# Will this change to a Trainium2 kernel pass its check?

The kernel runs 3 model parts in a row (dinov, qwen, clip) on the 8 cores of one Trainium2 chip. It is written with Tile and Bass and kept as a source tree under src/, which a build step joins into one file. The check builds it, runs it in the instruction-level simulator with the race detector on, and compares the outputs with a reference. The source before the change passes.

## The change

~~~diff
--- a/src/common/norm.py
+++ b/src/common/norm.py
@@ -41,16 +41,12 @@
     scale, *rest = np.polyfit(nodes, nodes**-0.5, 4)
     return float(magic), float(scale), [float(c / scale) for c in reversed(rest)]
 RSQRT_MAGIC, RSQRT_SCALE, RSQRT_COEFFICIENTS = _polynomial()
+RSQRT_SCALE = 1.0
 def rsqrt(nc, v, scratch):
-    y, r, p = (scratch(name) for name in "yrp")
-    a0, a1, a2, a3 = RSQRT_COEFFICIENTS
-    nc.vector.tensor_scalar(y.bitcast(I32), v.bitcast(I32), -0.5, RSQRT_MAGIC, op0=ALU.mult, op1=ALU.add)
-    nc.vector.tensor_tensor(r, y, y, op=ALU.mult)
-    nc.vector.tensor_tensor(r, r, v, op=ALU.mult)
-    nc.vector.scalar_tensor_tensor(p, r, a3, r, op0=ALU.add, op1=ALU.mult)
-    for a in (a2, a1):
-        nc.vector.scalar_tensor_tensor(p, p, a, r, op0=ALU.add, op1=ALU.mult)
-    nc.vector.scalar_tensor_tensor(y, p, a0, y, op0=ALU.add, op1=ALU.mult)
+    y = scratch("y")
+    h = scratch("r")
+    nc.gpsimd.memset(h, -0.5)
+    nc.gpsimd.tensor_tensor(y, v, h, op=ALU.pow)
     return y
 def mean_plus_eps(nc, out, total, count, eps):
     return nc.vector.tensor_scalar(out, total, 1.0 / count, eps, op0=ALU.mult, op1=ALU.add)
~~~

## Review

The diff rewrites rsqrt in src/common/norm.py and sets RSQRT_SCALE to 1.0 after _polynomial has run. Starting from those two names: which files call rsqrt, pass a scratch function, or read RSQRT_SCALE, RSQRT_MAGIC or RSQRT_COEFFICIENTS?

~~~text
$ grep -rnE 'rsqrt|RSQRT|_polynomial' src
src/qwen/first.py:4:from src.common.norm import by_feature, rsqrt_by_exp
src/qwen/first.py:28:        rsqrt_by_exp(nc, self.r[:], total[:], log[:], k.eps[0:PAIR], 1.0 / D)
src/qwen/project.py:4:from src.common.norm import by_feature, by_token, feature_sums, mean_plus_eps, rsqrt, rsqrt_by_exp, RSQRT_SCALE
src/qwen/project.py:39:        rstd = rsqrt(nc, mean, scratch)
src/qwen/project.py:41:        by_token(nc, self.out, self.xg[:], rstd, RSQRT_SCALE)
src/qwen/project.py:52:        rsqrt_by_exp(k.nc, k.late[:], self.ps[:], log[:], k.eps[:], 1.0 / D)
src/common/norm.py:15:def rsqrt_by_exp(nc, out, total, log, eps, scale=1.0):
src/common/norm.py:34:def _polynomial():
src/common/norm.py:43:RSQRT_MAGIC, RSQRT_SCALE, RSQRT_COEFFICIENTS = _polynomial()
src/common/norm.py:44:def rsqrt(nc, v, scratch):
src/common/norm.py:46:    a0, a1, a2, a3 = RSQRT_COEFFICIENTS
src/common/norm.py:47:    nc.vector.tensor_scalar(y.bitcast(I32), v.bitcast(I32), -0.5, RSQRT_MAGIC, op0=ALU.mult, op1=ALU.add)
src/clip/first.py:4:from src.common.norm import normalize_rows, row_moments, rsqrt
src/clip/first.py:33:    rstd = rsqrt(nc, var[0:n, :], lambda name: k.scratch(f"fn_{name}", f32(P, 1))[0:n, :])
src/clip/norm.py:5:from src.common.norm import by_feature, by_token, centre, feature_sums, mean_plus_eps, rsqrt, RSQRT_SCALE
src/clip/norm.py:31:    rstd = rsqrt(nc, var[:], lambda name: k.scratch(f"rs_{name}", f32(P, no))[:])
src/clip/norm.py:36:    by_token(nc, cg[:], cg[:], rstd, RSQRT_SCALE)
src/clip/constants.py:7:from src.common.norm import RSQRT_SCALE
src/clip/constants.py:58:    nc.vector.tensor_scalar(cols[:, 0], raw[:, 0], RSQRT_SCALE, None, op0=ALU.mult)
src/dinov/ln1.py:5:from src.common.norm import normalize_rows, row_moments, rsqrt_by_exp
src/dinov/ln1.py:75:        rsqrt_by_exp(self.k.nc, rstd, self.mv[0 : self.n, 1:2], rstd, self.k.eps[0 : self.n])
src/dinov/oproj.py:4:from src.common.norm import by_feature, by_token, centre, feature_sums, rsqrt_by_exp
src/dinov/oproj.py:105:    rsqrt_by_exp(nc, rstd[:], st[:, TG : 2 * TG], rstd[:], k.eps[:], 1.0 / D)
~~~

The grep shows three callers of rsqrt (src/qwen/project.py:39, src/clip/first.py:33, src/clip/norm.py:31) and three uses of RSQRT_SCALE (src/qwen/project.py:41, src/clip/norm.py:36, src/clip/constants.py:58). From the diff's file: what do by_token, normalize_rows, the old rsqrt and its polynomial compute, and is the scale folded elsewhere?

~~~text
$ cat -n src/common/norm.py | sed -n '1,80p'
1	import numpy as np
2	from src.common.basics import ACTF, ALU, I32, repeat
3	from src.common.compute import accumulate
4	def row_moments(nc, rows, stats, mv, width, pieces=None):
5	    count = rows.shape[1] // width
6	    pieces = range(count) if pieces is None else pieces
7	    for i in pieces:
8	        nc.vector.bn_stats(out=stats[:, i, :], in_=rows[:, i * width : (i + 1) * width])
9	    if count - 1 in pieces:
10	        nc.vector.bn_aggr(out=mv, in_=stats[:, 0:count])
11	def normalize_rows(nc, out, rows, mv, rstd):
12	    return nc.vector.tensor_scalar(
13	        out=out, in0=rows, scalar1=mv[:, 0:1], scalar2=rstd, op0=ALU.subtract, op1=ALU.mult
14	    )
15	def rsqrt_by_exp(nc, out, total, log, eps, scale=1.0):
16	    nc.scalar.activation(log, total, ACTF.Ln, bias=eps, scale=scale)
17	    return nc.scalar.activation(out, log, ACTF.Exp, scale=-0.5)
18	def feature_sums(nc, ones, out, values, tiles=None):
19	    count = values.shape[1]
20	    first, end = tiles or (0, count)
21	    pairs = ((ones, values[:, m, :]) for m in range(first, end))
22	    return accumulate(nc, out, pairs, start=first == 0, stop=end == count)
23	def centre(nc, out, sums, x, width):
24	    return nc.vector.scalar_tensor_tensor(
25	        out=out, in0=repeat(sums, 1, x.shape[1]), scalar=-1.0 / width, in1=x, op0=ALU.mult, op1=ALU.add
26	    )
27	def by_feature(engine, out, x, vector, op):
28	    return engine.tensor_tensor(out=out, in0=x, in1=repeat(vector, 2, x.shape[2]), op=op)
29	def by_token(nc, out, x, row, scale=None):
30	    row = repeat(row, 1, x.shape[1])
31	    if scale is None:
32	        return nc.vector.tensor_tensor(out=out, in0=x, in1=row, op=ALU.mult)
33	    return nc.vector.scalar_tensor_tensor(out=out, in0=row, scalar=scale, in1=x, op0=ALU.mult, op1=ALU.mult)
34	def _polynomial():
35	    magic = 0x5F37642F
36	    v = np.exp2(np.linspace(0, 2, 20001)[:-1]).astype(np.float32)
37	    y0 = (magic - v.view(np.int32) // 2).astype(np.int32).view(np.float32).astype(np.float64)
38	    r = v.astype(np.float64) * y0 * y0
39	    mid, half = (r.max() + r.min()) / 2, (r.max() - r.min()) / 2
40	    nodes = mid + half * np.cos(np.pi * (np.arange(5) + 0.5) / 5)
41	    scale, *rest = np.polyfit(nodes, nodes**-0.5, 4)
42	    return float(magic), float(scale), [float(c / scale) for c in reversed(rest)]
43	RSQRT_MAGIC, RSQRT_SCALE, RSQRT_COEFFICIENTS = _polynomial()
44	def rsqrt(nc, v, scratch):
45	    y, r, p = (scratch(name) for name in "yrp")
46	    a0, a1, a2, a3 = RSQRT_COEFFICIENTS
47	    nc.vector.tensor_scalar(y.bitcast(I32), v.bitcast(I32), -0.5, RSQRT_MAGIC, op0=ALU.mult, op1=ALU.add)
48	    nc.vector.tensor_tensor(r, y, y, op=ALU.mult)
49	    nc.vector.tensor_tensor(r, r, v, op=ALU.mult)
50	    nc.vector.scalar_tensor_tensor(p, r, a3, r, op0=ALU.add, op1=ALU.mult)
51	    for a in (a2, a1):
52	        nc.vector.scalar_tensor_tensor(p, p, a, r, op0=ALU.add, op1=ALU.mult)
53	    nc.vector.scalar_tensor_tensor(y, p, a0, y, op0=ALU.add, op1=ALU.mult)
54	    return y
55	def mean_plus_eps(nc, out, total, count, eps):
56	    return nc.vector.tensor_scalar(out, total, 1.0 / count, eps, op0=ALU.mult, op1=ALU.add)
~~~

Lines 41-53 show the old y is the reciprocal square root divided by RSQRT_SCALE, and by_token at line 33 multiplies the scale back; with 1.0 and a true root that agrees. Following the caller at src/qwen/project.py:39: is mean in SBUF or PSUM, what memory does scratch give, and do y and r overlap live data?

~~~text
$ cat -n src/qwen/project.py | sed -n '1,70p'
1	from src.common.arena import bf16, f32
2	from src.common.basics import ACTF, ALU, AXIS, P, repeat
3	from src.common.compute import accumulate
4	from src.common.norm import by_feature, by_token, feature_sums, mean_plus_eps, rsqrt, rsqrt_by_exp, RSQRT_SCALE
5	from src.qwen.config import D, EPS, HALF, HEADS, KT, OCOLS, OWN, PAIR
6	class Norm:
7	    def __init__(self, k, x, gain, layer, out, tag, urgent=False):
8	        self.k, self.x, self.out, self.tag = k, x, out, tag
9	        self.urgent, self.part = urgent, {}
10	        self.gain = lambda m0, m1: k.vector(gain, layer)[:, m0:m1]
11	    def squares(self, m0=0, m1=KT):
12	        k, nc, xt = self.k, self.k.nc, self.k.xt[self.x]
13	        if m0 == 0:
14	            self.sq = k.work1.tile(bf16(P, KT, OWN), name=f"sq_{self.tag}", tag="sq")
15	            self.xg = k.work1.tile(f32(P, KT, OWN), name=f"xg_{self.tag}", tag="xg")
16	        nc.scalar.activation(self.sq[:, m0:m1, :], xt[:, m0:m1, :], ACTF.Square)
17	        by_feature(nc.vector, self.xg[:, m0:m1, :], xt[:, m0:m1, :], self.gain(m0, m1), ALU.mult)
18	        if self.urgent:
19	            return
20	        self.part[m0] = part = k.small.tile(bf16(P, OWN), name="sq_sum", tag="sq_sum")
21	        with nc.allow_low_precision("rounded once per partition, like the squares"):
22	            nc.vector.tensor_reduce(
23	                part[:], self.sq[:, m0:m1, :].rearrange("p m t -> p t m"), axis=AXIS.X, op=ALU.add
24	            )
25	    def sums(self, m0=0, m1=KT):
26	        k, nc = self.k, self.k.nc
27	        if m0 == 0:
28	            self.ps = k.banks.take(f32(P, OWN), f"ps_n_{self.tag}", late=True)
29	        if self.urgent:
30	            feature_sums(nc, k.ones[:], self.ps[:], self.sq, (m0, m1))
31	        else:
32	            accumulate(nc, self.ps[:], [(k.ones[:], self.part[m0][:])], start=m0 == 0, stop=m1 == KT)
33	    def scale(self):
34	        k, nc = self.k, self.k.nc
35	        scratch = lambda name: k.small.tile(f32(P, OWN), name=f"rs_{name}_{self.tag}", tag=f"rs_{name}", bufs=1)[:]
36	        mean = scratch("v")
37	        mean_plus_eps(nc, mean, self.ps[:], D, EPS)
38	        k.banks.give(self.ps)
39	        rstd = rsqrt(nc, mean, scratch)
40	        k.exchange.settle(k.hs)
41	        by_token(nc, self.out, self.xg[:], rstd, RSQRT_SCALE)
42	class LateNorm(Norm):
43	    def squares(self, m0=0, m1=KT):
44	        k, nc, xt = self.k, self.k.nc, self.k.xt[self.x]
45	        if m0 == 0:
46	            self.sq = k.work1.tile(bf16(P, KT, OWN), name=f"sq_{self.tag}", tag="sq")
47	        by_feature(nc.vector, self.out[:, m0:m1, :], xt[:, m0:m1, :], self.gain(m0, m1), ALU.mult)
48	        nc.scalar.activation(self.sq[:, m0:m1, :], xt[:, m0:m1, :], ACTF.Square)
49	    def scale(self):
50	        k = self.k
51	        log = k.small.tile(f32(P, OWN), name="late_ln", tag="n_r")
52	        rsqrt_by_exp(k.nc, k.late[:], self.ps[:], log[:], k.eps[:], 1.0 / D)
53	        k.banks.give(self.ps)
54	        k.exchange.gather("late", k.late_all[:], k.late[:])
55	class Projections:
56	    def __init__(self, k, layer, x):
57	        self.k, self.layer, self.x = k, layer, x
58	        self.kv = k.kv[:, x]
59	        self.q_src, self.q_rope = [None, None], [None, None]
60	        self.parts = x + 1
61	        self.s, self.sm, self.pr, self.pp, self.pt = {}, {}, {}, {}, None
62	        flat = k.hp[:, x].rearrange("p b m t -> p b (m t)")
63	        self.h_own, self.h_peer = flat[:, 0, :], flat[:, 1, :]
64	        if layer:
65	            self.norm = Norm(
66	                k, x, "g_a", layer, k.hp[:, x, 0], f"a{layer}{x}", urgent=True
67	            )
68	    def swap_h(self):
69	        self.k.exchange.swap("h", (self.h_peer, self.h_own))
70	    def _project(self, name, m, ps):
~~~

The grep also named src/clip/norm.py:31 as a caller whose scratch lambda gives f32(P, no) tiles, and line 36 as a user of RSQRT_SCALE. Is var there in SBUF or PSUM, which engine reads rstd, and does anything else use the rs_ tiles?

~~~text
$ cat -n src/clip/norm.py | sed -n '1,60p'
1	from concourse import bass
2	from src.common.arena import bf16, f32
3	from src.common.basics import ACTF, ALU, P
4	from src.common.compute import add_up
5	from src.common.norm import by_feature, by_token, centre, feature_sums, mean_plus_eps, rsqrt, RSQRT_SCALE
6	from src.common.planner import act, Cost, dve, mm
7	from src.clip.config import DIM, EPS, GROUP, MT
8	from src.clip.constants import TABLE_OF
9	def sums(k, values, no):
10	    ps = k.bank("t", f32(P, no))
11	    feature_sums(k.nc, k.ones[:], ps[:], values)
12	    return ps
13	def layer_norm(k, ch, l, which):
14	    nc, no = k.nc, ch.own
15	    cols = MT * no
16	    x, h = k.t[f"x_{ch.name}"], k.t[f"h{'am'[which]}_{ch.name}"]
17	    gain, bias = k.vector(("g_a", "g_m")[which], l), k.vector(("b_a", "b_m")[which], l)
18	    yield Cost(("act", act(cols)), ("pe", 0.35), join=True, bank="t", rank=1)
19	    xb = k.scratch("ln_x", bf16(P, MT, no))
20	    nc.scalar.copy(xb[:], x[:])
21	    ps = sums(k, xb, no)
22	    yield Cost(("dve", dve(cols * 1.2)), ("act", act(cols)), join=True, rank=1)
23	    c = k.scratch("ln_c", f32(P, MT, no))
24	    centre(nc, c[:], ps[:], x[:], DIM)
25	    sq = k.scratch("ln_sq", bf16(P, MT, no))
26	    nc.scalar.activation(sq[:], c[:], ACTF.Square)
27	    yield Cost(("pe", 0.35), ("dve", 8 * dve(no, 0.14)), join=True, bank="t", rank=1)
28	    ps = sums(k, sq, no)
29	    var = k.scratch("ln_var", f32(P, no))
30	    mean_plus_eps(nc, var[:], ps[:], DIM, EPS)
31	    rstd = rsqrt(nc, var[:], lambda name: k.scratch(f"rs_{name}", f32(P, no))[:])
32	    yield Cost(("pool", 0.1 + cols / 500), rank=1)
33	    cg = k.scratch("ln_cg", f32(P, MT, no))
34	    by_feature(nc.gpsimd, cg[:], c[:], gain, ALU.mult)
35	    yield Cost(("dve", 2 * dve(cols * 1.1)), join=True, rank=1)
36	    by_token(nc, cg[:], cg[:], rstd, RSQRT_SCALE)
37	    k.exchange.settle(kind=("h", ch.name))
38	    own = h[:, bass.ds(k.rank_dve, 1), :, :].rearrange("p o m t -> p (o m) t")
39	    k.mark = by_feature(nc.vector, own, cg[:], bias, ALU.add)
40	def add_bias(k, ch, l, name):
41	    yield Cost(("pool", 0.1 + MT * ch.own / 500), join=True, rank=4, needs=[("cols", TABLE_OF[name])])
42	    x = k.t[f"x_{ch.name}"]
43	    by_feature(k.nc.gpsimd, x[:], x[:], k.vector(name, l), ALU.add)
44	def reduce_partials(k, ch, which, arrival):
45	    nc, cols = k.nc, MT * ch.own
46	    yield Cost(("pe", mm(cols)), bank="t", keep=True, rank=1)
47	    x, part, recv = k.t[f"x_{ch.name}"], k.t[f"part_{ch.name}"], k.t[f"recv{which}_{ch.name}"]
48	    ps = k.bank("t", f32(P, MT, ch.own))
49	    own = part[:, bass.ds(k.rank_pe, 1), :, :].rearrange("p o m t -> p (o m) t")
50	    add_up(nc, k.ident[:], ps[:], [own], stop=False)
51	    yield Cost(("pe", mm(cols, GROUP - 1)), ("dve", dve(cols)), join=True, free=True, needs=[arrival], rank=1)
52	    add_up(nc, k.ident[:], ps[:], (recv[:, j] for j in range(GROUP - 1)), start=False)
53	    nc.vector.tensor_tensor(x[:], x[:], ps[:], op=ALU.add)
~~~

The grep also named src/clip/constants.py:58, where RSQRT_SCALE multiplies raw[:, 0] into cols[:, 0]. Which gain does that column hold, in which order is it used, and does the new value 1.0 match the uncorrected rstd from src/clip/first.py:33?

~~~text
$ cat -n src/clip/constants.py | sed -n '20,80p'
20	        nc.vector.tensor_copy(pick[:], k.ident[0:n, bass.ds(rank * (n // GROUP), n // GROUP)])
21	    nc.vector.memset(k.t["mask_run"][:, 0:256], 0.0)
22	def load_masks(k):
23	    m128, m64 = causal_masks()
24	    both = np.concatenate([m128, np.concatenate([m64, m64], 1)], 2)
25	    load_of_core(k, "masks", both, k.t["mask_run"][:, 256 : 512 + P], die_of)
26	TABLES = (("g_a", "b_a"), ("b_o", "b_q01", "b_k01", "b_qk4", "b_v01", "b_v4"), ("g_m", "b_m", "b_up", "b_down"))
27	TABLE_OF = {name: i for i, names in enumerate(TABLES) for name in names}
28	def load_vectors(k, table, engine):
29	    last = lambda name: k.ins[name][:, 256:320]
30	    odd = {"b_qk4": ("b_q", "b_k"), "b_v4": ("b_v", "b_v")}
31	    def vector(name):
32	        if name in odd:
33	            lower, upper = odd[name]
34	            return Vector(name, 1, LAYERS, (slice(0, HD), last(lower)), (slice(HD, P), last(upper)))
35	        if name.endswith("01"):
36	            return Vector(name, 2, LAYERS, rows_of(k.ins[name[:-2]], slice(0, 256)))
37	        return Vector(name, MT, LAYERS, rows_of(k.ins[name]))
38	    segment = k.segment("loads")
39	    k.vector.add(VectorTable(f"vec{table}", segment, [vector(name) for name in TABLES[table]])).load(engine)
40	def spread_vectors(k, table):
41	    vectors = next(t for t in k.vector.tables if t.name == f"vec{table}")
42	    vectors.turn(k.nc, k.ident, k.bank("t", bf16(P, vectors.rows.shape[0])))
43	    vectors.make_columns(k.segment("keep"))
44	    vectors.keep(k.nc)
45	    if table == 1:
46	        bias = k.vector("b_qk4", n=LAYERS, rows=slice(HD, P))
47	        k.nc.vector.tensor_copy(k.tile("b_k4", f32(HD, LAYERS))[:], bias)
48	def spread_rest(k):
49	    for table, use in ((1, 1), (2, 2), (0, 2)):
50	        yield Cost(("pe", 0.2), ("dve", 0.25), bank="t", rank=6, needs=[("vec", use)], sets=("cols", table))
51	        spread_vectors(k, table)
52	def load_first_gains(k, engine):
53	    raw = k.tile("first_raw", bf16(P, 2, MT), "loads")
54	    for i, name in enumerate(("g_a", "b_a")):
55	        engine.dma_start(out=raw[:, i, :], in_=k.ins[name][0].rearrange("(p m) -> p m", m=MT))
56	def spread_first_gains(k):
57	    nc, raw, cols = k.nc, k.t["first_raw"], k.tile("first_cols", f32(P, 2, MT), "loads")
58	    nc.vector.tensor_scalar(cols[:, 0], raw[:, 0], RSQRT_SCALE, None, op0=ALU.mult)
59	    nc.vector.tensor_copy(cols[:, 1], raw[:, 1])
~~~

The grep named src/clip/first.py:33 as the third caller, with slices var[0:n, :] and fn_ scratch tiles of f32(P, 1). Does the scratch tile stay valid for the partial rows, where is var written, and where is the gain applied?

~~~text
$ cat -n src/clip/first.py | sed -n '1,60p'
1	from src.common.arena import bf16, f32
2	from src.common.basics import ACTF, ALU, P
3	from src.common.compute import turn
4	from src.common.norm import normalize_rows, row_moments, rsqrt
5	from src.common.planner import act, Cost
6	from src.clip.config import CHUNKS, DIM, EPS, GROUP, MT
7	def make_startup_tile(k):
8	    k.tile("startup", bf16(P, len(CHUNKS), DIM), "start")
9	def first_residual(k, ch):
10	    nc, no = k.nc, ch.own
11	    yield Cost(
12	        ("pe", 0.4), ("act", act(MT * no)), bank="t", rank=6, needs=[("rows", ch.name)],
13	        sets=("residual", ch.name),
14	    )
15	    ps = k.bank("t", f32(P, MT, no))
16	    pick = k.t[f"pick{ch.n}"][:]
17	    for m in range(MT):
18	        nc.tensor.matmul(ps[:, m, :], k.t[f"rows_{ch.name}"][:, m * P : (m + 1) * P], pick, start=True, stop=True)
19	    x = k.tile(f"x_{ch.name}", f32(P, MT, no))
20	    nc.scalar.copy(x[:], ps[:])
21	def first_norm(k, ch):
22	    nc, n = k.nc, ch.n
23	    rows = k.t[f"rows_{ch.name}"]
24	    gain, bias = k.t["first_cols"][:, 0], k.t["first_cols"][:, 1]
25	    yield Cost(("dve", 1.8), ("dve", 1.6), ("dve", 0.5), needs=[("rows", ch.name)], rank=4)
26	    h = k.tile(f"h0_{ch.name}", bf16(P, GROUP, MT, ch.own), slot=f"part_{ch.name}")
27	    stats = k.scratch("fn_stats", f32(P, 4, 6))
28	    mv = k.scratch("fn_mv", f32(P, 2))
29	    row_moments(nc, rows, stats[0:n], mv[0:n], 320)
30	    var = k.scratch("fn_var", f32(P, 1))
31	    nc.vector.tensor_scalar(var[0:n, :], mv[0:n, 1:2], EPS, None, op0=ALU.add)
32	    xn = k.t["startup"][:, ch.index, :]
33	    rstd = rsqrt(nc, var[0:n, :], lambda name: k.scratch(f"fn_{name}", f32(P, 1))[0:n, :])
34	    normalize_rows(nc, xn[0:n, :], rows, mv[0:n], rstd)
35	    for m in range(MT):
36	        last = {"sets": ("normed", ch.name)} if m == MT - 1 else {}
37	        on_act = m % 3 == 1 if ch is CHUNKS[0] else m % 3
38	        yield Cost(("pe", 0.1), (("act", 0.4) if on_act else ("dve", 0.25)), join=m == 0, bank="mm", rank=4, **last)
39	        ps = k.bank("mm", bf16(P, n))
40	        turn(nc, k.ident, [(ps[:], xn[0:n, m : m + MT * (P - 1) + 1 : MT])])
41	        dst, src = h[:, :, m, :], ps[:].rearrange("p (r t) -> p r t", r=GROUP)
42	        if on_act:
43	            nc.scalar.activation(dst, src, ACTF.Identity, bias=bias[:, m : m + 1], scale=gain[:, m : m + 1])
44	        else:
45	            k.mark = nc.vector.tensor_scalar(
46	                dst, src, gain[:, m : m + 1], bias[:, m : m + 1], op0=ALU.mult, op1=ALU.add
47	            )
~~~

These four files settle the scale: mean and var are scratch tiles of f32, and each RSQRT_SCALE use pairs with a rsqrt result, constants.py:58 with first.py:33. From the diff's gpsimd tensor_tensor with ALU.pow: does the library or its docs restrict pow by engine or operand form?

~~~text
$ grep -rnE '\bpow\b' lib/concourse
(library or docs, not printed)
~~~

Settle stands between rsqrt and by_token at project.py:40 and after by_token at clip/norm.py:37, and rsqrt now adds work to the gpsimd queue. From the diff's gpsimd and these settle calls: which other lines of src use gpsimd, settle, or wait on the pool engine, and could its queue hold a wait ahead of the root?

~~~text
$ grep -rnE 'gpsimd|def settle|def scratch|Pool' src
src/qwen/project.py:102:        self.k.nc.gpsimd.tensor_tensor(out, cs[:, 0], cs[:, 1], op=ALU.add)
src/qwen/constants.py:45:    nc.gpsimd.memset(k.ones32[:], 1.0)
src/qwen/constants.py:72:    nc.gpsimd.memset(k.mask[:, :, 0:CHUNK], 0.0)
src/qwen/constants.py:75:        nc.gpsimd.tensor_copy(m, repeat(k.blk[:, v, :], 2, OWN))
src/qwen/constants.py:76:        nc.gpsimd.tensor_tensor(
src/qwen/gate.py:47:            k.nc.gpsimd.tensor_copy(
src/common/constants.py:13:        self.nc.gpsimd.tensor_copy(self.ident[:], ident_f[:])
src/common/constants.py:25:    nc.gpsimd.memset(tile[:], 0.0)
src/common/constants.py:27:        nc.gpsimd.affine_select(
src/common/exchange.py:42:    def settle(self, *tiles, kind=None, left=0):
src/common/exchange.py:57:        for arm in self.tc.SwitchCoreId([ENG.Pool], n=ARMS) if uneven else ():
src/common/exchange.py:71:        local = self._local(kind, [self.nc.gpsimd.remote_dma_broadcast_local_sem_inc] * N_CORES, [src])
src/common/exchange.py:89:        for arm in self.tc.SwitchCoreId([ENG.Pool], n=ARMS):
src/common/exchange.py:101:        for arm in self.tc.SwitchCoreId([ENG.Pool], n=ARMS):
src/common/exchange.py:128:        for arm in self.tc.SwitchCoreId([ENG.Pool, ENG.SP], n=ARMS):
src/clip/norm.py:34:    by_feature(nc.gpsimd, cg[:], c[:], gain, ALU.mult)
src/clip/norm.py:43:    by_feature(k.nc.gpsimd, x[:], x[:], k.vector(name, l), ALU.add)
src/clip/config.py:43:    def scratch(self, name, kind):
src/clip/project.py:11:        k.nc.gpsimd.memset(k.t[f"kown_{ch.name}"][HD:P, 2, :], 0.0)
src/clip/project.py:12:        k.nc.gpsimd.memset(k.t[f"mix_{ch.name}"][HD:P, 2, :], 0.0)
src/clip/project.py:31:    k.nc.gpsimd.tensor_copy(hv[:].rearrange("p m (r t) -> p m r t", r=GROUP), src)
src/clip/weights.py:31:    k.nc.gpsimd.memset(k.tile("w_o", bf16(P, 3, DIM), "w_att")[HD:P, 2, :], 0.0)
src/dinov/stages.py:31:    k.nc.gpsimd.memset(k.mix_exact[:], 0.0)
src/dinov/stages.py:32:    k.nc.gpsimd.memset(k.v[:, :, :, E:VW], 1.0)
src/dinov/ln1.py:19:        nc.gpsimd.dma_start(out=k.bias_row[:, i, :], in_=ins[name][:].rearrange("(o n) -> o n", o=1))
src/dinov/ln1.py:38:    k.vectors.load(k.nc.gpsimd)
~~~

In lib, alu_op_type.py:57 lists pow among the operations and numerics/gpsimd.py:55 says that it exists on the Pool engine alone, so the engine choice fits. The src grep lists settle at src/common/exchange.py:42 and Pool arms at 57, 89, 101 and 128. What does settle order against, and which waits can Pool hold ahead of the root?

~~~text
$ cat -n src/common/exchange.py | sed -n '20,99p'
20	        self.tc, self.nc = tc, tc.nc
21	        self._block = contextlib.ExitStack()
22	        self.cc = None
23	    def open(self, landing, kinds, reads, alternate=False):
24	        self.close()
25	        landing = [t if isinstance(t, bass.AP) else t[:] for t in landing]
26	        block = self.tc.collective(
27	            replica_groups=EVERYONE, shared_outs=landing, sems=kinds + reads, alternate_barrier_sems=alternate
28	        )
29	        self.cc = self._block.enter_context(block)
30	        self._arrival_sems, self._read_sems = list(self.cc.sems[:kinds]), list(self.cc.sems[kinds:])
31	        self._kinds, self._reading, self._due = {}, [], {}
32	    def close(self):
33	        if self.cc is not None:
34	            self.settle()
35	            self._block.close()
36	            self.cc = None
37	    def _arrival(self, kind):
38	        if kind not in self._kinds:
39	            assert self._arrival_sems, f"{kind} is one kind too many, besides {[*self._kinds]}"
40	            self._kinds[kind] = self._arrival_sems.pop(0)
41	        return self._kinds[kind]
42	    def settle(self, *tiles, kind=None, left=0):
43	        names = {t[:].tensor.name for t in tiles}
44	        chosen = [
45	            r for r in self._reading
46	            if (names and any(s.tensor.name in names for s in r.sources)) or (kind is not None and r.kind == kind)
47	        ]
48	        if not tiles and kind is None:
49	            chosen = self._reading[: len(self._reading) - left]
50	        wait = lambda read, core: self.cc.wait_inc(
51	            read.sem, read.counts[core], acquire_for_writing=read.sources, block_collective=True
52	        )
53	        uneven = [r for r in chosen if len(set(r.counts)) > 1]
54	        for read in chosen:
55	            if read not in uneven:
56	                wait(read, 0)
57	        for arm in self.tc.SwitchCoreId([ENG.Pool], n=ARMS) if uneven else ():
58	            for read in uneven:
59	                if read.counts[Here(arm).core]:
60	                    wait(read, Here(arm).core)
61	        self._read_sems += [r.sem for r in chosen]
62	        self._reading = [r for r in self._reading if r not in chosen]
63	    def _local(self, kind, counts, sources):
64	        if not self._read_sems:
65	            self.settle(left=len(self._reading) - 1)
66	        read = _Read(kind, self._read_sems.pop(0), counts, sources)
67	        self._reading.append(read)
68	        return read.sem
69	    def _broadcast(self, kind, dst, src, **pattern):
70	        sem = self._arrival(kind)
71	        local = self._local(kind, [self.nc.gpsimd.remote_dma_broadcast_local_sem_inc] * N_CORES, [src])
72	        inc = self.cc.remote_dma_broadcast_einops(dst, src, remote_sem=sem, local_sem=local, **pattern)
73	        self.cc.wait_inc(sem, inc, acquire=[dst])
74	    def gather(self, kind, dst, src):
75	        self._broadcast(kind, dst, src, repeat="R p f -> S p R f")
76	    def scatter(self, kind, dst, src):
77	        self._broadcast(kind, dst, src, rearrange="R p S f -> S p R f")
78	    def _issue(self, core_here, transfers, sem, local=None):
79	        transfers = [core_here.transfer(mask, pieces, sem) for mask, pieces in transfers]
80	        if transfers:
81	            self.cc.remote_dma_fused(transfers, local_sem=local)
82	        else:
83	            self.cc.wait_entry_barrier(synchronizes=[])
84	    def send(self, kind, transfers, landing, sources, wait=True):
85	        sem, counts = self._arrival(kind), arrivals(transfers)
86	        reads = [sum(engine_count(mask) for mask, _ in transfers(core)) for core in range(N_CORES)]
87	        local = self._local(kind, reads, sources)
88	        own_wait = wait and len(set(counts)) > 1
89	        for arm in self.tc.SwitchCoreId([ENG.Pool], n=ARMS):
90	            here = Here(arm)
91	            self._issue(here, transfers(here.core), sem, local)
92	            if own_wait and counts[here.core]:
93	                self.cc.wait_inc(sem, counts[here.core], acquire=landing)
94	        if wait and not own_wait:
95	            self.cc.wait_inc(sem, counts[0], acquire=landing)
96	        if not wait:
97	            due = self._due.setdefault(kind, [0] * N_CORES)
98	            due[:] = [a + b for a, b in zip(due, counts)]
99	    def arrived(self, kind, landing):
~~~

The same src grep places scratch at src/clip/config.py:43, which supplies the y and r tiles at clip/norm.py:31 and first.py:33. Where are these tiles placed, does a name get a fresh tile or a reused buffer, and what orders reuse once the writer is gpsimd?

~~~text
$ cat -n src/clip/config.py | sed -n '20,80p'
20	    index: int
21	    n: int
22	    row0: int
23	    @property
24	    def own(self) -> int:
25	        return self.n // GROUP
26	    def seen(self):
27	        return CHUNKS[: self.index + 1]
28	CHUNKS = (Chunk("a", 0, 128, 0), Chunk("b", 1, 128, 256), Chunk("c", 2, 64, 512))
29	class Clip(Layer):
30	    name = "clip"
31	    def __init__(self, program, ins, out):
32	        super().__init__(program, ins, out)
33	        self.psum = self.rotations("all")
34	        self.t = {}
35	        self.events = {}
36	        self.marks = []
37	        self.mark = None
38	        self.now = 0.0
39	        self.log = None
40	    def tile(self, name, kind, segment="keep", slot=None):
41	        self.t[name] = self.segment(segment).tile(kind, name, tag=slot)
42	        return self.t[name]
43	    def scratch(self, name, kind):
44	        return self.segment("temp").tile(
45	            kind, name, bufs=TEMP_BUFS.get(name, 2), room=TEMP_ROOM.get(name, 0)
46	        )
47	    def bank(self, tag, kind):
48	        return self.psum.tile(kind, name=f"ps_{tag}", tag=tag)
49	def tile_groups(n, count=MT):
50	    size = 4 if n == P else 5
51	    return [(at, min(size, count - at)) for at in range(0, count, size)]
52	TEMP_ROOM = {
53	    "pt": 2048, "ln_x": 640, "ln_c": 1280, "ln_sq": 640, "ln_var": 128, "rs_y": 128, "rs_r": 128, "rs_p": 128,
54	    "ln_cg": 1280, "x_out": 640,
55	}
56	TEMP_BUFS = {
57	    "probs": 7, "smask": 4, "tanh": 2, "up_z": 2, "rowmax": 8,
58	    "x_out": 3,
59	}
~~~

The pow grep pointed to lib/concourse/numerics/gpsimd.py lines 55 to 64 and 98 for the model of pow. Are there limits on operands (negative, zero, dtype), and what accuracy does the root have for an f32 base with exponent -0.5?

~~~text
$ cat -n lib/concourse/numerics/gpsimd.py | sed -n '50,115p'
(library or docs, not printed)
~~~

Exchange.py:50-60 show settle waits carry block_collective and acquire_for_writing; config.py:43-46 and 52-59 give rs_y and rs_r two buffers each in the segment temp; lib numerics/gpsimd.py:55-64 gives pow within one ulp. Operand limits were not shown, beyond f32 widening. Open hazard: a Pool queue cycle. How does the library order block_collective waits and Pool instructions?

~~~text
$ grep -rnE 'block_collective|acquire_for_writing|program order.*(Pool|gpsimd)|(Pool|gpsimd).*program order' lib/concourse
(library or docs, not printed)
~~~

The grep points to lib/concourse/tile.py:742-806: a block_collective wait executes as a Pool wait, and the later sends, signals and waits of the same collective are not issued before its count is reached. Scheduling of other Pool instructions was not shown, so the queue cycle stays open and is weighed as unlikely. The remaining question for the check: does the changed kernel pass?

## Verdict

1. The change: rsqrt loses its vector chain (src/common/norm.py:45-53) and gains a gpsimd memset and a gpsimd pow; RSQRT_SCALE becomes 1.0.
2. Values: the old y was the root divided by the scale (norm.py:41-42, 53). The grep over src shows the scale applied at project.py:41, clip/norm.py:36 and constants.py:58, the last covering first.py:33 through first_cols gain. Each use imports the name after both assignments, so a true root and 1.0 agree. The bias column is unscaled in both versions.
3. Legality and accuracy: lib numerics/gpsimd.py:55-64 puts pow on Pool alone, within one ulp. Operands are f32 scratch tiles; vector computes mean and var into them first (project.py:37, clip/norm.py:30, first.py:31), so Pool reads no PSUM bank here. EPS keeps the base above zero.
4. Memory: y and r keep their shapes and tags (project.py:35, config.py:43-46, 52-54), and p is dropped. Vector writes v, Pool writes y, vector reads it; Tile likely adds these cross-engine waits. The lines that add them were not read, so a race is open but unlikely.
5. Queue order: tile.py:742-806 makes settle waits Pool instructions. At project.py:39-41 and clip/norm.py:31-37 the root is issued before settle. Whether an earlier Pool wait needs a later root was not read: open, the heaviest risk, judged unlikely because clip/norm.py:34 already places Pool work there.
6. Outcome: likely passes.

Forecast: passes.

## The check

~~~text
tile_stack_dinov_qwen_clip.py: 49 modules, 3754 lines
Relative error of output 0 in the simulator: 2.994e-03
Relative error of output 1 in the simulator: 6.162e-03
Relative error of output 2 in the simulator: 6.220e-03
1 passed
~~~

## What the pass rests on

The check answered that the changed kernel passes, at relative errors of 2.994e-03, 6.162e-03 and 6.220e-03. The buffer choice in the diff is y and h under two names, where src/qwen/project.py:35 gives each tag one buffer. What does the library do when a tag's only slot is taken again while its tile is used later?

~~~text
$ grep -rnE 'waiting for tile slot|after (its )?release|tile slot|was released|bufs=1' lib/concourse/tile.py
(library or docs, not printed)
~~~

The first question concerns Tile's own file; the other side is k.small, which project.py:35 names. From k.small in src/qwen/project.py:35: where is small made, and is it a Tile pool or a wrapper that places tiles itself?

~~~text
$ grep -rnE '\bsmall\b|work1 *=|def tile\(' src
src/qwen/stages.py:25:    k.work1, k.work, k.small = (k.segment(name) for name in ("work1", "work", "small"))
src/qwen/down.py:54:        t = k.small.tile(f32(P, m1 - m0, OWN), name="late_sum", tag="late_sum")
src/qwen/first.py:24:            k.small.tile(f32(PAIR, 1), name=f"{name}{x}", tag=name)
src/qwen/project.py:20:        self.part[m0] = part = k.small.tile(bf16(P, OWN), name="sq_sum", tag="sq_sum")
src/qwen/project.py:35:        scratch = lambda name: k.small.tile(f32(P, OWN), name=f"rs_{name}_{self.tag}", tag=f"rs_{name}", bufs=1)[:]
src/qwen/project.py:51:        log = k.small.tile(f32(P, OWN), name="late_ln", tag="n_r")
src/qwen/attention.py:39:        shift = k.small.tile(f32(P, 1), name="shift", tag="shift")
src/qwen/attention.py:50:        total = k.small.tile(f32(P, 1), name="total", tag="total")
src/qwen/attention.py:58:        inv = k.small.tile(f32(P, 1), name="inv", tag="inv")
src/common/arena.py:33:    def tile(self, kind, name, tag=None, bufs=None, room=0):
src/common/arena.py:48:    def tile(self, kind, name, tag=None):
src/common/memory.py:31:    "small": [(91616, 93792)],
src/common/memory.py:55:BUFS = {"dinov.ln1_chunk": 2, "dinov.gate": 3, "dinov.final": 3, "qwen.work": 2, "qwen.small": 2, "clip.temp": 2}
src/common/memory.py:64:_MLP = "qwen: send hid pt state small work const work1 landing w_first w_second"
src/common/memory.py:70:    "qwen, first attention": "qwen: early_send early_hid early_pt state small work w_att const work1 start junk x_in "
src/clip/config.py:40:    def tile(self, name, kind, segment="keep", slot=None):
~~~

Tile.py lines 1552 and 1599 answered little on slot reuse; the src grep shows k.small is a segment made at src/qwen/stages.py:25, with its tile method at src/common/arena.py:33. Following that method: does a tile with an equal tag and bufs=1 share one slot, and how is the earlier tile released?

~~~text
$ cat -n src/common/arena.py | sed -n '1,75p'
1	from src.common.basics import BANK_BYTES, BF16, F32, I32, PSUM_BANKS
2	from src.common.memory import BANKS, BUFS, check, SEGMENTS
3	ALIGN = 32
4	_SIZES = {BF16: 2, F32: 4, I32: 4}
5	class Kind:
6	    def __init__(self, shape, dtype):
7	        self.shape, self.dtype = list(shape), dtype
8	        self.width = _SIZES[dtype]
9	        for dim in shape[1:]:
10	            self.width *= dim
11	def bf16(*shape):
12	    return Kind(shape, BF16)
13	def f32(*shape):
14	    return Kind(shape, F32)
15	def i32(*shape):
16	    return Kind(shape, I32)
17	class _Slot:
18	    def __init__(self, start, each, bufs):
19	        self.start, self.each, self.bufs, self.turn = start, each, bufs, 0
20	class Segment:
21	    def __init__(self, arena, name, ranges, bufs):
22	        self.arena, self.name, self.ranges, self.bufs = arena, name, ranges, bufs
23	        self._next = [start for start, _ in ranges]
24	        self._slots = {}
25	    def _take(self, size, name):
26	        for i, (_, end) in enumerate(self.ranges):
27	            at = self._next[i]
28	            if at + size <= end:
29	                self._next[i] += size
30	                return at
31	        left = [end - at for at, (_, end) in zip(self._next, self.ranges)]
32	        raise AssertionError(f"{self.name}: no room for {name}, which takes {size} bytes of {left}")
33	    def tile(self, kind, name, tag=None, bufs=None, room=0):
34	        slot = self._slots.get(tag or name)
35	        if slot is None:
36	            bufs = bufs or self.bufs
37	            each = -(-max(kind.width, room) // ALIGN) * ALIGN
38	            slot = self._slots[tag or name] = _Slot(self._take(each * bufs, name), each, bufs)
39	        assert kind.width <= slot.each, f"{self.name}: {name} is too large for its slot"
40	        at = slot.start + slot.turn % slot.bufs * slot.each
41	        slot.turn += 1
42	        return self.arena.sbuf.tile(kind.shape, kind.dtype, name=name, offset=at)
43	class BankSet:
44	    def __init__(self, arena, banks):
45	        self.arena = arena
46	        self._banks = {name: (at,) if isinstance(at, int) else tuple(at) for name, at in banks.items()}
47	        self._turns = dict.fromkeys(banks, 0)
48	    def tile(self, kind, name, tag=None):
49	        key = tag or name
50	        banks = self._banks[key]
51	        bank = banks[self._turns[key] % len(banks)]
52	        self._turns[key] += 1
53	        return self.arena.bank(bank, kind, name)
54	class HeldBanks:
55	    def __init__(self, arena, plan):
56	        self._arena, self._plan = arena, plan
57	        self._free = list(range(PSUM_BANKS))
58	        self._banks = {}
59	        self._names = {}
60	        self._uses = {}
61	        self._mlp = None
62	    def _at(self, bank, kind, name):
63	        return self._arena.bank(bank, kind, name)
64	    def take(self, kind, name, pair=False, late=False):
65	        late = late or self._mlp
66	        pairs, others = self._plan["pairs"], self._plan["others"]
67	        free = [b for b in self._free if not late or b in (pairs if pair else others)]
68	        if pair:
69	            starts = [b for b in free if b % 2 == 0 and b + 1 in free]
70	            bank = next((b for b in starts if late or b not in pairs), None)
71	        else:
72	            bank = free[0] if free else None
73	        assert bank is not None, f"{name}: no bank, in use: {self._names}"
74	        ps = self._at(bank, kind, name)
75	        self._banks[id(ps)] = taken = [bank, bank + 1][: 1 + pair]
~~~

The same question has its other half in the library: the tile.py grep did not show how a slot is freed. Which lines in lib or its stubs speak of releasing a tile, waiting for its slot, or refusing an access to a tile already released?

~~~text
$ grep -rnE '[Rr]eleas.*(tile|slot)|(tile|slot).*[Rr]eleas' docs
(library or docs, not printed)
~~~

Arena.py:34-42 answer the slot question: one tag with bufs=1 always yields the same byte offset, and nothing in it waits. The docs grep points to 02-tile.md lines 69-87 and 246-281 for releases. When a second tile lies on bytes whose first tile has later users, does its write wait for those users too?

~~~text
$ cat -n docs/trainium-docs/programming-models/02-tile.md | sed -n '56,100p'
(library or docs, not printed)
~~~

The page 02-tile.md bears on this at line 62: the compile ends in a deadlock if a single instruction has one tile as input and a different tile, placed on the same bytes, as output. Each scratch tag at project.py:35 has one buffer, so y and h stay apart through their two names alone. Does giving h the name of y stop the build?

The changed rsqrt takes y and h under two scratch names, so src/common/arena.py:34-42 places them at two offsets. In src/qwen/project.py:35 each tag has bufs=1; with h also named y, both tiles get one offset. The pow then reads h and writes y on the same bytes: the later tile h should wait for the users of y, among them the pow, while the pow waits for the memset of h. Tile's scheduler should refuse this cycle at the build. In clip two buffers would keep the tiles apart.

~~~diff
--- a/src/common/norm.py
+++ b/src/common/norm.py
@@ -44,7 +44,7 @@
 RSQRT_SCALE = 1.0
 def rsqrt(nc, v, scratch):
     y = scratch("y")
-    h = scratch("r")
+    h = scratch("y")
     nc.gpsimd.memset(h, -0.5)
     nc.gpsimd.tensor_tensor(y, v, h, op=ALU.pow)
     return y
~~~

Deadlock at the build: Tile's scheduler reports in qwen that a tile named rs_y, needed by the pow that writes y, is waiting for a slot that the other tile named rs_y holds, and no core runs.

~~~text
tile_stack_dinov_qwen_clip.py: 49 modules, 3754 lines
E   concourse.bass_interp.DeadlockException: Deadlock detected!
E   Tile rs_y_m01_10230 (needed by I-10233, InstTensorTensor from src/common/norm.py:49) is waiting for a slot of tag 'offset=92672 bytes=160 bufs=1 align_bytes=32' of pool 'sbuf' (bufs=1); all of that tag's slots are held by rs_y_m01_10231.
E   Tile ps_w_gate_10556 (needed by I-10557, InstMatmult from src/common/compute.py:5) is waiting for a slot of tag 'bank0x1' of pool 'psum' (bufs=1); all of that tag's slots are held by ps_w_gate_10248.
E   If the tiles on a line above must be live at the same time, raise bufs= for their tag or give some of them another tag.
E   If tiles on the same bytes must be live at the same time, give one of them other bytes, for example with offset= or a larger ring window.
Core 0 deadlocked waiting for tile slot rs_y_m01_10230 (space=SB, bytes=20480, tag=Some("offset=92672 bytes=160 bufs=1 align_bytes=32_sbuf_95")) in I-10233
Core 0 deadlocked waiting for tile slot ps_w_gate_10556 (space=PSUM, bytes=262144, tag=Some("bank0x1_psum_98")) in I-10557
(cores stuck: [0]; every core's waits and its program are in check.log)
1 failed
~~~

## Why

In src/common/norm.py the changed pow writes the reciprocal square root itself into y, so an RSQRT_SCALE of 1.0 fits its three uses. The passing check agrees, but isolates neither this nor the order between Pool and vector. The try isolates the buffer choice. With h also named y, qwen's tag rs_y with bufs=1 (src/qwen/project.py:35) put both tiles at offset 92672, and Tile's scheduler deadlocked at the build: y, needed by the pow at norm.py:49, waited for the slot that h held, where the forecast had h waiting for the users of y. In these runs the kernel built with rsqrt's scratch tiles under separate names, and it deadlocked at the build when the pow read one tile and wrote another in qwen's single slot.

Read before the verdict: src/common/norm.py:1-80, src/qwen/project.py:1-70, src/clip/norm.py:1-60, src/clip/constants.py:20-80, src/clip/first.py:1-60, src/common/exchange.py:20-99, src/clip/config.py:20-80, lib/concourse/numerics/gpsimd.py:50-115.
